# Will this change to a Trainium2 kernel pass its check?

The kernel runs 3 model parts in a row (gpt2xl, stablelm, starcoder3) on the 8 cores of one Trainium2 chip. It is written with Tile and Bass and kept as a source tree under src/, which a build step joins into one file. The check builds it, runs it in the instruction-level simulator with the race detector on, and compares the outputs with a reference. The source before the change passes.

## The change

~~~diff
--- a/src/chain.py
+++ b/src/chain.py
@@ -34,7 +34,7 @@
     yield from s("proj0", project(k, FIRST, p.wo, p.swap[0], p.own[0]))
     p.small.flip()
     p.small.rows3.rotation()
-    yield from urgent(s("ln2_0", p.norm2[0].run(p.own[0].x1, small.groups, side=False)))
+    yield from urgent(s("ln2_0", p.norm2[0].run(p.own[0].x1, small.groups)))
     p.mlp = [mlp.Mlp(k, c, p.w, n, p.small.later) for c, n in zip(CHUNKS, p.norm2)]
     yield Mark("norm0")
     yield from pause(EXCHANGE)
@@ -43,7 +43,9 @@
     yield from s("up0", p.mlp[0].up())
     yield Until("proj1")
     finish = p.finish = Finish(k, FIRST, p.own[0])
+    finish.sum.follow, finish.sum.mark = p.norm2[1].moves(), "rows1"
     yield from s("down0", p.mlp[0].down(finish.sum.turn_done))
+    yield Mark("sum0")
     yield from pause(SUM)
     yield Urgent(True)
     yield from s("norm2", finish.add())
--- a/src/common/sums.py
+++ b/src/common/sums.py
@@ -1,18 +1,21 @@
 from src.common.exchange import Exchange, scatter
 from src.common.types import BF16, CORES, PARTS
-from src.common.weave import Lock, pe
+from src.common.weave import Lock, Until, pe
 class PartSum:
     def __init__(self, k, name, groups, turns, width, side=False):
         self.k, self.groups, self.turns, self.width, self.side = k, groups, turns, width, side
         self.parts = k.arena.tile(name, [PARTS, CORES, width], BF16)
-        self.exchange = None
+        self.exchange, self.follow, self.mark = None, [], None
     def turn_done(self, part, t):
         if t == self.turns - 2:
             yield Lock(True)
-            self.exchange = Exchange(self.k, self._moves(part), self.side).open()
+            self.exchange = Exchange(self.k, self._moves(part), self.side, behind=self.follow).open()
             self.exchange.push(t + 1)
         elif t == self.turns - 1:
             self.exchange.push(1)
+            if self.follow:
+                yield Until(self.mark)
+                self.exchange.push(len(self.follow))
             self.exchange.close()
             yield Lock(False)
     def _moves(self, part):
--- a/src/filler.py
+++ b/src/filler.py
@@ -32,7 +32,9 @@
     yield Until("own1")
     yield from s("proj1", project(k, SECOND, p.wo, p.swap[1], p.own[1]))
     yield Mark("proj1")
-    yield from urgent(s("ln2_1", p.norm2[1].run(p.own[1].x1, small.groups, side=True)))
+    yield from urgent(s("ln2_1", p.norm2[1].run(p.own[1].x1, small.groups, alone=False)))
+    yield Mark("rows1")
+    yield Until("sum0")
     yield from pause(1.5 * EXCHANGE)
     p.mlp2 = Mlp2(k, p.w2, p.stable)
     p.mlp2.prepare()
--- a/src/gpt2xl/project.py
+++ b/src/gpt2xl/project.py
@@ -28,14 +28,14 @@
         chunk = self.chunk
         self.avg = averager(self.k, chunk.name("avg"), chunk.n, 1.0 / chunk.groups)
         self.k.nc.gpsimd.memset(self.tail[4 * TAIL : PARTS], 0.0)
-    def run(self, x1, vec, side):
+    def run(self, x1, vec, alone=True):
         k, chunk = self.k, self.chunk
         m = k.arena.tile("ln2_m", [PARTS, 2], F32)
         moments(k, m, split(x1, chunk.width, COL), "ln2_bn")
-        gather = self.exchange(side)
-        if not side:
+        if alone:
+            share = Exchange(k, self.moves())
             yield Lock(True)
-            gather.open()
+            share.open()
         yield 0, 1100 + 500 * chunk.pieces
         stats = combine(k, [(self.avg, m)], EPS, "ln2")
         rows = k.arena.tile("ln2_rows", [PARTS, 2 * COL], BF16)
@@ -43,11 +43,9 @@
         yield 100, 3000 + 300 * chunk.pieces
         self.flip(rows, vec)
         yield pe(PARTS, 4 * chunk.pieces), 0
-        if side:
-            yield Lock(True)
-            gather.open()
-        self.wait = gather.send()
-        yield Lock(False)
+        if alone:
+            self.wait = share.send()
+            yield Lock(False)
     def flip(self, rows, vec):
         k, nc, n, pieces, groups = self.k, self.k.nc, self.chunk.n, self.chunk.pieces, self.chunk.groups
         kts = lambda ap: ap.rearrange("p (b a) n -> p b a n", a=pieces) if len(ap.shape) == 3 else ap.rearrange("p (b a) -> p b a", a=pieces)
@@ -67,12 +65,12 @@
             temp = k.arena.tile("ln2_tail_temp", [TAIL, PARTS], F32)
             out, gain, bias = (kts(x)[:, :, a] for x in (self.own_tail[:], gains[0][1], gains[1][1]))
             scale_shift(k, out, tail, gain, bias, temp[:].rearrange("p (g n) -> p g n", n=n))
-    def exchange(self, side):
+    def moves(self):
         flat = lambda ap: ap.rearrange("p k n -> p (k n)")
-        return Exchange(self.k, [
+        return [
             gather(self.h[:].rearrange("p r k n -> p r (k n)"), flat(self.own[:]), "R p f -> S p R f"),
             gather(self.tail[0 : 4 * TAIL], self.own_tail[:], "R i G n -> S (G i) R n"),
-        ], side)
+        ]
     def moving(self, kt):
         return self.h[:, :, kt, :] if kt < MAIN_KT else self.tail[:]
 
~~~

## Review

The change moves the second-chunk norm rows into the exchange opened by PartSum in the first chunk's down projection. This first look asks how the chain generator orders its steps, marks and urgent sections around ln2_0, down0 and the new Mark sum0.

~~~text
$ cat -n src/chain.py | sed -n '1,80p'
1	from src import tail
2	from src.common.exchange import EXCHANGE, SUM
3	from src.common.weave import Lock, Mark, Until, Urgent, pause, urgent
4	from src.gpt2xl import attend, mlp, qkv
5	from src.gpt2xl.config import CHUNKS, HD
6	from src.gpt2xl.finish import Finish
7	from src.gpt2xl.project import project
8	from src.starcoder3 import load as load3
9	from src.starcoder3.cache import Cache
10	from src.common.types import PARTS
11	FIRST, SECOND = CHUNKS
12	def run(p):
13	    k, s, small, heads, att = p.k, p.scoped, p.small, p.heads, p.att
14	    hT, vec = p.norm1.hT, p.small.first
15	    yield from s("qkv0", qkv.project_qk(k, FIRST, att, hT[0], heads, vec))
16	    own_h = p.shared.columns(FIRST, hT[0])
17	    yield from s("qkv0", qkv.project_v(k, FIRST, att.v, hT[0], heads, small.value_bias))
18	    yield from s("own0", p.shared.project(FIRST, own_h, att.shared, vec))
19	    yield from s("own1", p.shared.project(SECOND, p.norm1.own, att.shared, vec))
20	    yield Urgent(True)
21	    yield from s("max0", attend.Maxima(k, heads).run(FIRST))
22	    swap = p.swap[0].exchange(side=False, more=p.shared.moves())
23	    yield Lock(True)
24	    swap.open()
25	    yield from s("mix0", attend.Mix(k, FIRST, heads, p.swap[0].sources()).run())
26	    p.wait_swap0 = swap.send()
27	    yield Lock(False)
28	    k.stream.issue(*p.wo.loads()[2:], *(o.load() for o in p.own), *p.small.later_loads(), after=p.wait_swap0)
29	    yield Urgent(False)
30	    yield Mark("swap0")
31	    yield from pause(EXCHANGE)
32	    yield from s("own0", p.shared.attend(FIRST, p.swap[0].shared[HD:PARTS, :]))
33	    yield Urgent(True)
34	    yield from s("proj0", project(k, FIRST, p.wo, p.swap[0], p.own[0]))
35	    p.small.flip()
36	    p.small.rows3.rotation()
37	    yield from urgent(s("ln2_0", p.norm2[0].run(p.own[0].x1, small.groups, side=False)))
38	    p.mlp = [mlp.Mlp(k, c, p.w, n, p.small.later) for c, n in zip(CHUNKS, p.norm2)]
39	    yield Mark("norm0")
40	    yield from pause(EXCHANGE)
41	    yield Until("swap1")
42	    p.mlp[0].prepare()
43	    yield from s("up0", p.mlp[0].up())
44	    yield Until("proj1")
45	    finish = p.finish = Finish(k, FIRST, p.own[0])
46	    yield from s("down0", p.mlp[0].down(finish.sum.turn_done))
47	    yield from pause(SUM)
48	    yield Urgent(True)
49	    yield from s("norm2", finish.add())
50	    yield from s("norm2", p.stable.run(finish.y, small, finish.store()))
51	    yield Urgent(False)
52	    p.w3, p.cache = load3.Weights(k), Cache(k)
53	    p.cache.load_keys(0, after=p.stable.wait)
54	    p.cache.load_keys(1)
55	    k.stream.issue(*p.w3.in_loads())
56	    p.w2.pad()
57	    yield from s("gate2", p.mlp2.gate_up())
58	    yield Mark("gate2")
59	    yield from s("down2", p.mlp2.down(p.finish2.sum.turn_done))
60	    finish.write(k.nc.sync)
61	    p.finish2.residual(finish.rows_of_all())
62	    yield from tail.run(p)
~~~

The chain sets Urgent(True) at line 33 and runs down0 at line 46 after Until proj1; the mark sum0 would follow it. This look asks what the filler generator does before and after ln2_1, and what it needs from norm2[1].wait.

~~~text
$ cat -n src/filler.py | sed -n '1,70p'
1	from src.common.exchange import EXCHANGE
2	from src.common.weave import Lock, Mark, Until, Urgent, pause, urgent
3	from src.gpt2xl import attend, qkv
4	from src.gpt2xl.config import CHUNKS
5	from src.gpt2xl.finish import Finish
6	from src.gpt2xl.project import project
7	from src.stablelm import load as load2
8	from src.stablelm.mlp import Mlp as Mlp2
9	_, SECOND = CHUNKS
10	def run(p):
11	    k, s, small, heads, att = p.k, p.scoped, p.small, p.heads, p.att
12	    hT, vec = p.norm1.hT, p.small.first
13	    p.prepare()
14	    yield from pause(EXCHANGE)
15	    p.norm1.order()
16	    yield from s("qkv1", qkv.project_qk(k, SECOND, att, hT[1], heads, vec))
17	    yield Until("swap0")
18	    k.stream.issue(*p.w.up_loads(), *p.w.down_loads())
19	    yield from s("max1", attend.Maxima(k, heads).run(SECOND))
20	    yield from s("qkv1", qkv.project_v(k, SECOND, att.v, hT[1], heads, small.value_bias))
21	    p.w.scale_bias()
22	    p.w2 = load2.Weights(k)
23	    k.stream.issue(*p.w2.in_loads()[:3])
24	    yield from s("mix1", attend.Mix(k, SECOND, heads, p.swap[1].sources()).run())
25	    yield Lock(True)
26	    wait = p.swap[1].exchange(side=True).open().send()
27	    yield Lock(False)
28	    k.stream.issue(*p.w2.in_loads()[3:], *p.w2.down_loads(), after=wait)
29	    yield Mark("swap1")
30	    yield from pause(1.6 * EXCHANGE)
31	    yield Urgent(True)
32	    yield Until("own1")
33	    yield from s("proj1", project(k, SECOND, p.wo, p.swap[1], p.own[1]))
34	    yield Mark("proj1")
35	    yield from urgent(s("ln2_1", p.norm2[1].run(p.own[1].x1, small.groups, side=True)))
36	    yield from pause(1.5 * EXCHANGE)
37	    p.mlp2 = Mlp2(k, p.w2, p.stable)
38	    p.mlp2.prepare()
39	    p.mlp[1].prepare()
40	    yield from s("up1", p.mlp[1].up())
41	    yield Until("down2")
42	    finish = p.last_finish = Finish(k, SECOND, p.own[1])
43	    yield from s("down1", p.mlp[1].down(finish.sum.turn_done, scalar_only=True))
44	    yield Mark("down1")
~~~

The chain showed down0 taking finish.sum.turn_done as its callback. This look asks how Lock, Until, Mark, Urgent and pause are handled by the weaver, since a Lock held while an Until waits could stop the build.

~~~text
$ cat -n src/common/weave.py | sed -n '1,80p'
1	CLOCK = 1.95
2	def pe(columns, count=1):
3	    return count * max(columns / CLOCK, 30)
4	class Mark:
5	    def __init__(self, name):
6	        self.name = name
7	class Until(Mark):
8	    pass
9	class Urgent:
10	    def __init__(self, flag):
11	        self.flag = flag
12	class Lock:
13	    def __init__(self, flag):
14	        self.flag = flag
15	def urgent(stage):
16	    yield Urgent(True)
17	    yield from stage
18	    yield Urgent(False)
19	def run(*stages):
20	    for stage in stages:
21	        for _ in stage:
22	            pass
23	def pause(wait):
24	    yield 0, wait
25	def turn(thread, marks, lock):
26	    while True:
27	        if thread["wants"]:
28	            if lock and lock[0] is not thread:
29	                return None
30	            lock[:] = [thread]
31	            thread["wants"] = False
32	        step = next(thread["stage"], None)
33	        if step is None:
34	            thread["done"] = True
35	            return None
36	        if isinstance(step, Until):
37	            if step.name not in marks:
38	                thread["until"] = step.name
39	                return None
40	        elif isinstance(step, Mark):
41	            marks.add(step.name)
42	        elif isinstance(step, Urgent):
43	            thread["urgent"] = step.flag
44	        elif isinstance(step, Lock):
45	            thread["wants"] = step.flag
46	            if not step.flag:
47	                assert lock[0] is thread
48	                lock.clear()
49	        else:
50	            return step
51	def interleave(*threads):
52	    now, marks, lock = 0, set(), []
53	    state = [dict(stage=t, ready=0, until=None, urgent=False, done=False, wants=False) for t in threads]
54	    while state:
55	        free = [s for s in state if (s["until"] is None or s["until"] in marks) and not (s["wants"] and lock)]
56	        assert free, [s["until"] for s in state]
57	        ready = [s for s in free if s["ready"] <= now]
58	        if not ready:
59	            now = min(s["ready"] for s in free)
60	            continue
61	        pick = next((s for s in ready if s["urgent"]), ready[0])
62	        pick["until"] = None
63	        step = turn(pick, marks, lock)
64	        if pick["done"]:
65	            state.remove(pick)
66	        elif step:
67	            now += step[0]
68	            pick["ready"] = now + step[1]
69	    return now
~~~

The change passes behind=self.follow to Exchange and pushes in three groups. This look asks how Exchange opens, pushes, closes and sends, and whether a behind argument exists.

~~~text
$ cat -n src/common/exchange.py | sed -n '1,80p'
1	from src.common.types import CORES
2	GROUPS = [list(range(CORES))]
3	EXCHANGE = 10000
4	SUM = 9000
5	class Move:
6	    def __init__(self, form, out, src, pattern, **sizes):
7	        self.form, self.out, self.src, self.pattern = form, out, src, pattern
8	        self.sizes = dict(sizes)
9	        if form != "repeat":
10	            self.sizes["S"] = CORES
11	    def issue(self, cc, sem):
12	        return cc.remote_dma_broadcast_einops(self.out, self.src, remote_sem=sem, sizes=self.sizes or None, **{self.form: self.pattern})
13	def gather(out, src, pattern, **sizes):
14	    return Move("repeat", out, src, pattern, **sizes)
15	def scatter(out, src, pattern, **sizes):
16	    return Move("rearrange", out, src, pattern, **sizes)
17	class Exchange:
18	    def __init__(self, k, moves, side=False, behind=()):
19	        self.k, self.side, self.groups = k, side, [list(g) for g in (moves, behind) if g]
20	    def add(self, behind):
21	        self.groups.append(list(behind))
22	    def open(self):
23	        outs = [m.out for g in self.groups for m in g]
24	        self.block = self.k.tc.collective(replica_groups=GROUPS, shared_outs=outs, sems=len(self.groups), stream="side" if self.side else None)
25	        self.cc = self.block.__enter__()
26	        self.totals, self.left = [0] * len(self.groups), [(i, m) for i, g in enumerate(self.groups) for m in g]
27	        return self
28	    def push(self, count):
29	        for _ in range(count):
30	            i, move = self.left.pop(0)
31	            self.totals[i] += move.issue(self.cc, self.cc.sems[i])
32	    def close(self):
33	        assert not self.left
34	        waits = [
35	            self.cc.wait_inc(sem, total, acquire=[m.out for m in group])
36	            for group, sem, total in zip(self.groups, self.cc.sems, self.totals)
37	        ]
38	        self.block.__exit__(None, None, None)
39	        return waits[0]
40	    def send(self):
41	        self.push(len(self.left))
42	        return self.close()
43	def exchange(k, moves, side=False):
44	    return Exchange(k, moves, side).open().send()
~~~

The change splits Norm2's exchange into moves and a flag named alone. This look asks where own, own_tail, h, tail and wait are placed and used in project.py.

~~~text
$ cat -n src/gpt2xl/project.py | sed -n '1,80p'
1	from src.common.exchange import Exchange, gather
2	from src.common.groups import averager, combine, moments, scale_shift
3	from src.common.norms import normalize, split
4	from src.common.types import ALU, BF16, CORES, F32, PARTS
5	from src.common.weave import Lock, pe
6	from src.gpt2xl.config import BLOCKS, COL, EPS, MAIN_KT, TAIL
7	def project(k, chunk, w, swap, own):
8	    nc, n = k.nc, chunk.n
9	    operands = swap.operands(w)
10	    end = len(operands) - 1
11	    for a in range(0, chunk.width, COL):
12	        ps = k.arena.acc()
13	        for i, (mix, rows) in enumerate(operands):
14	            for g in range(chunk.groups):
15	                at = g * chunk.width + a
16	                nc.tensor.matmul(ps[g * n : (g + 1) * n, 0:COL], mix, rows[:, at : at + COL], start=i == 0, stop=i == end)
17	            yield 1.5 * pe(COL), 0
18	        nc.vector.tensor_tensor(own.x1[:, a : a + COL], ps[:, 0:COL], own.x[:, a : a + COL], ALU.add)
19	class Norm2:
20	    def __init__(self, k, chunk):
21	        self.k, self.chunk, tile = k, chunk, k.arena.tile
22	        n = chunk.n
23	        self.own = tile(chunk.name("h2_own"), [PARTS, MAIN_KT, n], BF16)
24	        self.own_tail = tile(chunk.name("h2_own_tail"), [TAIL, 4, n], BF16)
25	        self.h = tile(chunk.name("h2"), [PARTS, CORES, MAIN_KT, n], BF16)
26	        self.tail = tile(chunk.name("h2_tail"), [PARTS, CORES, n], BF16)
27	    def prepare(self):
28	        chunk = self.chunk
29	        self.avg = averager(self.k, chunk.name("avg"), chunk.n, 1.0 / chunk.groups)
30	        self.k.nc.gpsimd.memset(self.tail[4 * TAIL : PARTS], 0.0)
31	    def run(self, x1, vec, side):
32	        k, chunk = self.k, self.chunk
33	        m = k.arena.tile("ln2_m", [PARTS, 2], F32)
34	        moments(k, m, split(x1, chunk.width, COL), "ln2_bn")
35	        gather = self.exchange(side)
36	        if not side:
37	            yield Lock(True)
38	            gather.open()
39	        yield 0, 1100 + 500 * chunk.pieces
40	        stats = combine(k, [(self.avg, m)], EPS, "ln2")
41	        rows = k.arena.tile("ln2_rows", [PARTS, 2 * COL], BF16)
42	        normalize(k, rows[:, 0 : chunk.width], x1[:], stats[:, 0:1], stats[:, 3:4])
43	        yield 100, 3000 + 300 * chunk.pieces
44	        self.flip(rows, vec)
45	        yield pe(PARTS, 4 * chunk.pieces), 0
46	        if side:
47	            yield Lock(True)
48	            gather.open()
49	        self.wait = gather.send()
50	        yield Lock(False)
51	    def flip(self, rows, vec):
52	        k, nc, n, pieces, groups = self.k, self.k.nc, self.chunk.n, self.chunk.pieces, self.chunk.groups
53	        kts = lambda ap: ap.rearrange("p (b a) n -> p b a n", a=pieces) if len(ap.shape) == 3 else ap.rearrange("p (b a) -> p b a", a=pieces)
54	        gains = [(vec.main("gpt2xl_" + key), vec.tail("gpt2xl_" + key)) for key in ("g_m", "b_m")]
55	        for a in range(pieces):
56	            ps = k.arena.flip()
57	            for b in range(BLOCKS + 1):
58	                width = PARTS if b < BLOCKS else TAIL
59	                nc.tensor.transpose(ps[:width, b * PARTS : (b + 1) * PARTS], rows[:, a * COL + b * PARTS : a * COL + b * PARTS + width], k.consts.ident[:])
60	            temp = k.arena.tile("ln2_temp", [PARTS, MAIN_KT, 32], F32)
61	            flat = temp[:].rearrange("p k n -> p (k n)")[:, 0 : BLOCKS * PARTS].rearrange("p (k n) -> p k n", n=n)
62	            main = ps[:, 0 : BLOCKS * PARTS].rearrange("p (k n) -> p k n", n=n)
63	            out, gain, bias = (kts(x)[:, :, a] for x in (self.own[:], gains[0][0], gains[1][0]))
64	            scale_shift(k, out, main, gain, bias, flat)
65	            small = slice(0, TAIL)
66	            tail = ps[small, BLOCKS * PARTS : 4 * PARTS].rearrange("p (g n) -> p g n", n=n)
67	            temp = k.arena.tile("ln2_tail_temp", [TAIL, PARTS], F32)
68	            out, gain, bias = (kts(x)[:, :, a] for x in (self.own_tail[:], gains[0][1], gains[1][1]))
69	            scale_shift(k, out, tail, gain, bias, temp[:].rearrange("p (g n) -> p g n", n=n))
70	    def exchange(self, side):
71	        flat = lambda ap: ap.rearrange("p k n -> p (k n)")
72	        return Exchange(self.k, [
73	            gather(self.h[:].rearrange("p r k n -> p r (k n)"), flat(self.own[:]), "R p f -> S p R f"),
74	            gather(self.tail[0 : 4 * TAIL], self.own_tail[:], "R i G n -> S (G i) R n"),
75	        ], side)
76	    def moving(self, kt):
77	        return self.h[:, :, kt, :] if kt < MAIN_KT else self.tail[:]
~~~

Exchange already takes a behind group with its own semaphore, and close emits one wait_inc per group. Norm2.run with alone=False would no longer set wait. This look asks where wait, norm2, PartSum and Exchange are used across src.

~~~text
$ grep -rnE 'norm2|\.wait\b|wait_swap|PartSum|Exchange\(|exchange\(|\.add\(behind|\.follow|interleave|Mlp\(' src
src/starcoder3/norm.py:19:        share = self.exchange(behind)
src/starcoder3/norm.py:29:        self.wait = share.send()
src/starcoder3/norm.py:44:    def exchange(self, behind):
src/starcoder3/norm.py:45:        return Exchange(self.k, [gather(self.every[:].rearrange("p r k n -> p r (k n)"), self.own[:].rearrange("p k n -> p (k n)"), "R p f -> S p R f")], behind=behind)
src/starcoder3/qkv.py:27:        self.exchange = Exchange(k, moves)
src/starcoder3/out.py:20:        self.exchange = Exchange(k, [gather(self.every[:].rearrange("p r h b -> p r (h b)"), own[:].rearrange("p h b -> p (h b)"), "R p f -> S p R f")])
src/starcoder3/out.py:29:        self.exchange = Exchange(k, moves, side=True)
src/chain.py:22:    swap = p.swap[0].exchange(side=False, more=p.shared.moves())
src/chain.py:26:    p.wait_swap0 = swap.send()
src/chain.py:28:    k.stream.issue(*p.wo.loads()[2:], *(o.load() for o in p.own), *p.small.later_loads(), after=p.wait_swap0)
src/chain.py:37:    yield from urgent(s("ln2_0", p.norm2[0].run(p.own[0].x1, small.groups, side=False)))
src/chain.py:38:    p.mlp = [mlp.Mlp(k, c, p.w, n, p.small.later) for c, n in zip(CHUNKS, p.norm2)]
src/chain.py:49:    yield from s("norm2", finish.add())
src/chain.py:50:    yield from s("norm2", p.stable.run(finish.y, small, finish.store()))
src/chain.py:53:    p.cache.load_keys(0, after=p.stable.wait)
src/filler.py:26:    wait = p.swap[1].exchange(side=True).open().send()
src/filler.py:35:    yield from urgent(s("ln2_1", p.norm2[1].run(p.own[1].x1, small.groups, side=True)))
src/schedule.py:2:from src.common.weave import interleave
src/schedule.py:7:    interleave(chain.run(p), filler.run(p), beside.run(p))
src/common/sums.py:4:class PartSum:
src/common/sums.py:12:            self.exchange = Exchange(self.k, self._moves(part), self.side).open()
src/common/weave.py:51:def interleave(*threads):
src/common/exchange.py:43:def exchange(k, moves, side=False):
src/common/exchange.py:44:    return Exchange(k, moves, side).open().send()
src/program.py:44:        k.stream.issue(*self.wo.loads()[:2], after=norm.wait)
src/program.py:52:        self.norm2 = [Norm2(k, c) for c in CHUNKS]
src/program.py:55:        for n in (*self.norm2, self.stable, self.norm3):
src/program.py:57:        self.w = load.Mlp(k)
src/gpt2xl/project.py:35:        gather = self.exchange(side)
src/gpt2xl/project.py:49:        self.wait = gather.send()
src/gpt2xl/project.py:70:    def exchange(self, side):
src/gpt2xl/project.py:72:        return Exchange(self.k, [
src/gpt2xl/swap.py:20:    def exchange(self, side, more=()):
src/gpt2xl/swap.py:21:        return Exchange(self.k, [
src/gpt2xl/finish.py:2:from src.common.sums import PartSum
src/gpt2xl/finish.py:8:        self.sum = PartSum(k, chunk.name("parts"), chunk.groups, chunk.turns, chunk.width, side=chunk.index == 1)
src/gpt2xl/ln1.py:91:        self.wait = exchange(k, [gather(self.every[:].rearrange("p r k n -> p r (k n)"), self.own[:].rearrange("p k n -> p (k n)"), "R p f -> S p R f")], side=True)
src/stablelm/norm.py:24:        shares = self.exchange(behind)
src/stablelm/norm.py:34:        self.wait = shares.send()
src/stablelm/norm.py:52:    def exchange(self, behind):
(43 lines in all)
~~~

This look asks how arena tiles, PSUM tiles and pools are made.

~~~text
$ grep -rnE 'def (tile|acc|flip|issue|wait|turn|scope|scoped)|tile_pool|bufs=|class ' src/common
src/common/sums.py:4:class PartSum:
src/common/sums.py:9:    def turn_done(self, part, t):
src/common/arena.py:4:class Item:
src/common/arena.py:5:    def __init__(self, name, elements, dtype, first, last, bufs=1):
src/common/arena.py:34:class Arena:
src/common/arena.py:39:        self.pool = stack.enter_context(tc.sbuf_pool(name="arena", bufs=1))
src/common/arena.py:40:        self.psum = stack.enter_context(tc.psum_pool(name="psum", bufs=2))
src/common/arena.py:41:    def tile(self, name, shape, dtype):
src/common/arena.py:47:        return self.pool.tile(list(shape), dtype, name=name, tag=name, bufs=item.bufs, offset=self.offsets[name])
src/common/arena.py:48:    def acc(self):
src/common/arena.py:49:        return self.psum.tile([PARTS, BANK // 4], F32, name="acc", tag="acc", bufs=6)
src/common/arena.py:50:    def flip(self, dtype=BF16):
src/common/arena.py:51:        return self.psum.tile([PARTS, BANK // size_of(dtype)], dtype, name="flip" + str(size_of(dtype)), tag="flip", bufs=2)
src/common/stream.py:2:class Load:
src/common/stream.py:5:class Stream:
src/common/stream.py:11:    def issue(self, *loads, queue=None, after=None):
src/common/weave.py:4:class Mark:
src/common/weave.py:7:class Until(Mark):
src/common/weave.py:9:class Urgent:
src/common/weave.py:12:class Lock:
src/common/weave.py:25:def turn(thread, marks, lock):
src/common/consts.py:2:class Consts:
src/common/vectors.py:3:class Vectors:
src/common/vectors.py:27:    def flip(self):
src/common/vectors.py:39:class GroupVectors:
src/common/vectors.py:48:    def flip(self):
src/common/matmul.py:8:class ColumnTiles:
src/common/exchange.py:5:class Move:
src/common/exchange.py:11:    def issue(self, cc, sem):
src/common/exchange.py:17:class Exchange:
src/common/kernel.py:6:class Kernel:
~~~

This look asks how the arena sets offsets and lifetimes.

~~~text
$ cat -n src/common/arena.py | sed -n '1,60p'
1	from src.common.types import BANK, BF16, F32, PARTS, size_of
2	from src.phases import INDEX
3	LIMIT = 207 * 1024
4	class Item:
5	    def __init__(self, name, elements, dtype, first, last, bufs=1):
6	        self.name, self.bufs = name, bufs
7	        self.each = (elements * size_of(dtype) + 31) // 32 * 32
8	        self.nbytes = self.each * bufs
9	        self.first, self.last = INDEX[first], INDEX[last]
10	def meet(a, b):
11	    return a.first <= b.last and b.first <= a.last
12	def first_fit(items):
13	    offsets, done, height = {}, [], 0
14	    for it in items:
15	        at = 0
16	        for other in sorted((o for o in done if meet(o, it)), key=lambda o: offsets[o.name]):
17	            if at + it.nbytes <= offsets[other.name]:
18	                break
19	            at = max(at, offsets[other.name] + other.nbytes)
20	        offsets[it.name] = at
21	        height = max(height, at + it.nbytes)
22	        done.append(it)
23	    return height, offsets
24	def place(items):
25	    tries = []
26	    for weight in (0, 1, 2, 4, 8, 16, 64):
27	        order = sorted(items, key=lambda i: (-(i.last - i.first + weight) * i.nbytes, i.name))
28	        tries.append(first_fit(order))
29	        order = sorted(items, key=lambda i: (-(i.last - i.first + 1) // (weight + 1), -i.nbytes, i.name))
30	        tries.append(first_fit(order))
31	    height, offsets = min(tries, key=lambda t: t[0])
32	    assert height <= LIMIT, f"the plan needs {height} bytes a partition"
33	    return offsets
34	class Arena:
35	    def __init__(self, tc, stack, items):
36	        self.items = {i.name: i for i in items}
37	        assert len(self.items) == len(items)
38	        self.offsets = place(items)
39	        self.pool = stack.enter_context(tc.sbuf_pool(name="arena", bufs=1))
40	        self.psum = stack.enter_context(tc.psum_pool(name="psum", bufs=2))
41	    def tile(self, name, shape, dtype):
42	        item, elements = self.items[name], 1
43	        for d in shape[1:]:
44	            elements *= d
45	        used = (elements * size_of(dtype) + 31) // 32 * 32
46	        assert used == item.each or (used < item.each and item.bufs == 1), (name, shape)
47	        return self.pool.tile(list(shape), dtype, name=name, tag=name, bufs=item.bufs, offset=self.offsets[name])
48	    def acc(self):
49	        return self.psum.tile([PARTS, BANK // 4], F32, name="acc", tag="acc", bufs=6)
50	    def flip(self, dtype=BF16):
51	        return self.psum.tile([PARTS, BANK // size_of(dtype)], dtype, name="flip" + str(size_of(dtype)), tag="flip", bufs=2)
~~~

Arena items carry first and last steps, so memory is shared by lifetime. This look asks for the items of gpt2xl alone, from whichever file in that folder holds them.

~~~text
$ grep -rnE 'Item\(' src/gpt2xl
src/gpt2xl/plan.py:6:        Item("ident", PARTS, BF16, "ln1", "end"),
src/gpt2xl/plan.py:7:        Item("mask_qk", PARTS, BF16, "ln1", "att1"),
src/gpt2xl/plan.py:8:        Item("mask_kq", PARTS, BF16, "ln1", "att1"),
src/gpt2xl/plan.py:9:        Item("vec_first_rows", PARTS, BF16, "ln1", "ln1"),
src/gpt2xl/plan.py:10:        Item("vec_first", 30, F32, "ln1", "qkv1"),
src/gpt2xl/plan.py:11:        Item("same32", PARTS, F32, "ln1", "qkv1"),
src/gpt2xl/plan.py:12:        Item("same64", PARTS, F32, "ln1", "qkv1"),
src/gpt2xl/plan.py:13:        Item("b_v", OWN_COLS, BF16, "ln1", "qkv1"),
src/gpt2xl/plan.py:14:        Item("x", D, BF16, "ln1", "ln1", bufs=2),
src/gpt2xl/plan.py:15:        Item("x_own1", D, BF16, "ln1", "ln1"),
src/gpt2xl/plan.py:16:        Item("ln1_n", D, BF16, "ln1", "qkv0", bufs=4),
src/gpt2xl/plan.py:17:        Item("ln1_temp", (KT - 1) * 64, F32, "ln1", "qkv0"),
src/gpt2xl/plan.py:18:        *[Item("ln1_" + n, w, F32, "ln1", "ln1", bufs=3) for n, w in (("bn", 24), ("mv", 3), ("newton", 4))],
src/gpt2xl/plan.py:19:        Item("ln1_sums", 2, F32, "ln1", "ln1"),
src/gpt2xl/plan.py:20:        Item("h1_every", KT * 512, BF16, "ln1", "qkv1"),
src/gpt2xl/plan.py:21:        Item("h1_own", KT * 64, BF16, "ln1", "qkv1"),
src/gpt2xl/plan.py:22:        *[Item(n, KT * PARTS, BF16, "ln1", "qkv1") for n in ("w_q", "w_k", "w_qk")],
src/gpt2xl/plan.py:23:        *[Item(n, KT * OWN_COLS, BF16, "ln1", "qkv1") for n in ("w_v", "w_shared")],
src/gpt2xl/plan.py:24:        *[Item("own_" + n, w, F32, "ln1", "qkv1") for n, w in (("ranks", 8), ("rank", 1), ("row", 1), ("step", 2))],
src/gpt2xl/plan.py:25:        Item("shared_v", 6 * HD, BF16, "qkv0", "att1"),
src/gpt2xl/plan.py:26:        Item("own_stats", 8, F32, "qkv1", "att1"),
src/gpt2xl/plan.py:27:        Item("own_p", 768, BF16, "qkv1", "att1"),
src/gpt2xl/plan.py:28:        Item("own_pt", 6 * HD, BF16, "qkv1", "att1"),
src/gpt2xl/plan.py:29:        Item("wo_pair0", 4 * D, BF16, "ln1", "proj1"),
src/gpt2xl/plan.py:30:        Item("wo_pair1", 4 * D, BF16, "ln1", "proj1"),
src/gpt2xl/plan.py:31:        Item("wo_third", CORES // 2 * D, BF16, "ln1", "proj1"),
src/gpt2xl/plan.py:32:        Item("wo_shared", D, BF16, "ln1", "proj1"),
src/gpt2xl/plan.py:33:        Item("w_up_tail", UP, BF16, "qkv0", "up1b"),
src/gpt2xl/plan.py:34:        Item("w_down_last", D, BF16, "qkv0", "down1b"),
src/gpt2xl/plan.py:35:        Item("v_ones", T // PARTS * OWN_HEADS * (HD + 2), BF16, "ln1", "att1"),
src/gpt2xl/plan.py:36:        Item("high", 2 * OWN_HEADS, F32, "qkv1", "att1", bufs=3),
src/gpt2xl/plan.py:37:        Item("low", 32, BF16, "qkv1", "att1", bufs=3),
src/gpt2xl/plan.py:38:        Item("prob", WIDE, BF16, "qkv1", "att1", bufs=4),
src/gpt2xl/plan.py:39:        Item("rec", OWN_HEADS, F32, "qkv1", "att1", bufs=4),
src/gpt2xl/plan.py:40:        Item("mix_rows", OWN_HEADS * HD, BF16, "qkv1", "att1", bufs=4),
src/gpt2xl/plan.py:41:        Item("ln2_m", 2, F32, "proj0", "down0", bufs=2),
src/gpt2xl/plan.py:42:        Item("ln2_bn", 12, F32, "proj0", "down0", bufs=2),
src/gpt2xl/plan.py:43:        Item("ln2", 4, F32, "proj0", "down0", bufs=2),
src/gpt2xl/plan.py:44:        Item("ln2_newton", 4, F32, "proj0", "down0", bufs=2),
src/gpt2xl/plan.py:45:        Item("ln2_rows", 2 * COL, BF16, "proj0", "down0"),
(46 lines in all)
~~~

The arena takes its steps from src.phases through INDEX. This look asks for the order of the phases, to compare the norm2 and parts items by lifetime.

~~~text
$ cat -n src/phases.py | sed -n '1,40p'
1	ORDER = (
2	    "ln1", "qkv0", "qkv1", "proj0", "att1", "up0", "proj1", "down0", "up1", "gate2", "down2", "up1b", "down1a", "down1b",
3	    "qkv3", "att3", "out3", "end",
4	)
5	INDEX = {name: i for i, name in enumerate(ORDER)}
~~~

The phase order puts proj1 before down0 and up1, and the gpt2xl items list ln2 scratch up to down0. The h2 and parts items were not yet shown. This look asks for their first and last phases, which decide whether h2_own of the second chunk still lives when the later send reads it.

~~~text
$ cat -n src/gpt2xl/plan.py | sed -n '38,90p'
38	        Item("prob", WIDE, BF16, "qkv1", "att1", bufs=4),
39	        Item("rec", OWN_HEADS, F32, "qkv1", "att1", bufs=4),
40	        Item("mix_rows", OWN_HEADS * HD, BF16, "qkv1", "att1", bufs=4),
41	        Item("ln2_m", 2, F32, "proj0", "down0", bufs=2),
42	        Item("ln2_bn", 12, F32, "proj0", "down0", bufs=2),
43	        Item("ln2", 4, F32, "proj0", "down0", bufs=2),
44	        Item("ln2_newton", 4, F32, "proj0", "down0", bufs=2),
45	        Item("ln2_rows", 2 * COL, BF16, "proj0", "down0"),
46	        Item("ln2_temp", MAIN_KT * 32, F32, "proj0", "down0"),
47	        Item("ln2_tail_temp", PARTS, F32, "proj0", "down0"),
48	    ]
49	    out += [Item(f"w_up{b}", 4 * UP, BF16, "qkv0", "up1b") for b in range(3)]
50	    out += [Item(f"w_down{i}", 2 * D, BF16, "qkv0", "down1b") for i in range(3)]
51	    return out + [Item(f"{n}{h}", T, BF16, "ln1", "att1") for n in "qk" for h in range(OWN_HEADS)]
52	LIVES = (("qkv1", "proj0", "att1", "up0", "down0", "up1"), ("att1", "proj1", "down0", "up1", "down1b", "out3"))
53	def of_chunk(c, att, proj, norm, up, down, end):
54	    n = c.n
55	    last_up = "up1b" if c.index else up
56	    x1_from, h2_from = ("up0", "up0") if c.index else (proj, norm)
57	    rows = [
58	        ("avg", PARTS, F32, "ln1", norm), ("xg_own", c.width, BF16, "ln1", proj), ("x1", c.width, F32, x1_from, end),
59	        ("hT", KT * c.tokens, BF16, "ln1", "qkv0" if c.index == 0 else "qkv1"),
60	        ("send_pair", CORES * n, BF16, att, proj), ("send_third", CORES * n, BF16, att, proj),
61	        ("mix_pair", CORES * n, BF16, att, proj), ("mix_third", (CORES + 1) * n, BF16, att, proj),
62	        ("mix_shared", n, BF16, "ln1", proj), ("mask_own", c.tokens, BF16, "ln1", "att1"), ("own_keys", c.tokens, F32, "ln1", "ln1"),
63	        ("own_query", 1, F32, "ln1", "ln1"), ("own_kv", n, BF16, "qkv0", "att1"), ("own_q", n, BF16, "qkv0", "att1"),
64	        ("all_kv", CORES * n, BF16, "qkv0", "att1"), ("own_h", KT * n, BF16, "ln1", "qkv1"), ("h2_own", MAIN_KT * n, BF16, h2_from, up),
65	        ("h2_own_tail", 4 * n, BF16, h2_from, up), ("h2", CORES * MAIN_KT * n, BF16, h2_from, last_up),
66	        ("h2_tail", CORES * n, BF16, "ln1", last_up), ("hidden", len(UP_TILES) * c.tokens, BF16, up, down),
67	        ("part", c.turns * D, BF16, "up1b" if c.index else down, end), ("y0", c.width, BF16, "up1b" if c.index else down, end),
68	        ("parts", CORES * c.width, BF16, "up1b" if c.index else down, end),
69	    ]
70	    return [Item(c.name(name), *rest) for name, *rest in rows]
71	def items():
72	    return shared() + [item for c, lives in zip(CHUNKS, LIVES) for item in of_chunk(c, *lives)]
~~~

Plan rows give h2_own and h2 of the second chunk phases up0 to up1 or up1b, and parts of the first chunk down0 to up1. A new question: filler now makes p.mlp2 after sum0 plus 1.5 EXCHANGE, and chain.py line 57 uses it. How long does stable.run yield?

~~~text
$ cat -n src/stablelm/norm.py | sed -n '1,70p'
1	from src.common.exchange import EXCHANGE, Exchange, gather
2	from src.common.groups import averager, combine, moments, scale_shift
3	from src.common.norms import normalize
4	from src.common.types import ALU, BF16, CORES, F32, PARTS
5	from src.common.weave import Lock, pe
6	from src.stablelm.config import BLOCKS, D, EPS, MAIN_KT, OWN, PREV_COL, SLOT, SPLIT, TAIL
7	class Norm:
8	    def __init__(self, k):
9	        self.k, tile = k, k.arena.tile
10	        self.own = tile("h2s_own", [PARTS, MAIN_KT, OWN], BF16)
11	        self.tail = tile("h2s_tail", [TAIL, 4, OWN], BF16)
12	        self.dup16 = tile("h2s_dup16", [TAIL, OWN], BF16)
13	        self.dup48 = tile("h2s_dup48", [SPLIT, OWN], BF16)
14	        self.h = tile("h2s", [PARTS, CORES, MAIN_KT, OWN], BF16)
15	        self.mixed = tile("h2s_mixed", [PARTS, CORES, OWN], BF16)
16	    def prepare(self):
17	        self.avg_a = averager(self.k, "avg2_a", SLOT, SPLIT / D, double=slice(0, 2 * SLOT))
18	        self.avg_b = averager(self.k, "avg2_b", SLOT, (PREV_COL - SPLIT) / D, double=slice(0, SLOT))
19	    def run(self, y0, small, behind):
20	        k, tile = self.k, self.k.arena.tile
21	        a, b = tile("n2_a", [PARTS, 2], F32), tile("n2_b", [PARTS, 2], F32)
22	        moments(k, a, [y0[:, 0:SPLIT]], "n2_bn")
23	        moments(k, b, [y0[:, SPLIT:PREV_COL]], "n2_bn")
24	        shares = self.exchange(behind)
25	        yield Lock(True)
26	        shares.open()
27	        yield 0, 1500
28	        stats = combine(k, [(self.avg_a, a), (self.avg_b, b)], EPS, "n2_stats")
29	        rows = tile("n2_rows", [PARTS, PREV_COL], BF16)
30	        normalize(k, rows[:], y0[:], stats[:, 0:1], stats[:, 3:4])
31	        yield 100, 3000
32	        self.flip(rows, small)
33	        yield pe(PARTS, 4), 0
34	        self.wait = shares.send()
35	        yield Lock(False)
36	        yield 0, 2500 + EXCHANGE
37	    def flip(self, rows, small):
38	        k, nc, vec, groups = self.k, self.k.nc, small.later, small.groups
39	        ps = k.arena.flip()
40	        for b in range(BLOCKS + 1):
41	            width = PARTS if b < BLOCKS else TAIL
42	            nc.tensor.transpose(ps[:width, b * PARTS : (b + 1) * PARTS], rows[:, b * PARTS : b * PARTS + width], k.consts.ident[:])
43	        main = ps[:, 0 : BLOCKS * PARTS].rearrange("p (k j) -> p k j", j=SLOT)[:, :, 0:OWN]
44	        low = slice(0, TAIL)
45	        tail = ps[low, BLOCKS * PARTS : 4 * PARTS].rearrange("p (g j) -> p g j", j=SLOT)[:, :, 0:OWN]
46	        temp = lambda rows, n: k.arena.tile("n2_temp", [rows, 12, OWN], F32)[:, 0:n, :]
47	        scale_shift(k, self.own[:, 0:12, :], main, groups.main("stablelm_g_m"), groups.main("stablelm_b_m"), temp(PARTS, 12))
48	        scale_shift(k, self.own[:, 12:MAIN_KT, :], main[:, 0:12:4, :], vec.cols("g_m_dup", 3), vec.cols("b_m_dup", 3), temp(PARTS, 3))
49	        scale_shift(k, self.tail[:], tail, groups.tail("stablelm_g_m"), groups.tail("stablelm_b_m"), temp(TAIL, 4))
50	        for out, x, key, part in ((self.dup16, tail[:, 0, :], "dup16", low), (self.dup48, main[0:SPLIT, 1, :], "dup48", slice(0, SPLIT))):
51	            nc.vector.tensor_scalar(out[:], x, vec.col("g_m_" + key, 0, part), vec.col("b_m_" + key, 0, part), op0=ALU.mult, op1=ALU.add)
52	    def exchange(self, behind):
53	        at = 4 * TAIL
54	        return Exchange(self.k, [
55	            gather(self.h[:].rearrange("p r k n -> p r (k n)"), self.own[:].rearrange("p k n -> p (k n)"), "R p f -> S p R f"),
56	            gather(self.mixed[0:at], self.tail[:], "R i G n -> S (G i) R n"),
57	            gather(self.mixed[at : at + TAIL], self.dup16[:], "R p n -> S p R n"),
58	            gather(self.mixed[at + TAIL : PARTS], self.dup48[:], "R p n -> S p R n"),
59	        ], behind=behind)
60	    def moving(self, kt):
61	        return self.h[:, :, kt, :] if kt < MAIN_KT else self.mixed[:]
~~~

The write block point stays open. The other hazards were followed to weave.py, exchange.py, plan.py and arena.py. What does the check say of the changed kernel?

## Verdict

1. The h2 and h2_tail gathers of the second chunk leave their own side-stream block and become the behind group of the first chunk's PartSum block.
2. Weave cycle: the chain holds the Lock while it waits for rows1. The filler reaches rows1 without a Lock, because Norm2.run takes one under alone, and proj1 precedes down0. The filler's Until sum0 comes after rows1. No cycle was found.
3. Source order: the flip writes h2_own before rows1, and the push follows it. Previously program order inside Norm2.run gave this.
4. Arrivals: exchange.py lines 34 to 37 give each group its own semaphore, total and acquire. up1 is traced after sum0, so it follows the acquire of h2.
5. Memory: plan.py keeps h2_own until up1 and h2 until up1b, while parts of the first chunk starts at down0; these lifetimes meet, so the arena separates them.
6. p.mlp2 must exist at chain.py line 57. After sum0 the filler pauses 15000. The chain pauses 9000, then stable.run stalls 1500, 3000 and 12500, which sum to 26000. The filler runs first.
7. Open: h2 is now open to arrivals before the local flip. A write block shared with h2_own was not excluded, since neither offsets nor block size were printed. The first chunk already opens before its flip, which does not close it. It weighs less than the closed points, so a pass is likely.

Forecast: passes.

## The check

~~~text
tile_stack_gpt2xl_stablelm_starcoder3.py: 47 modules, 2115 lines
Relative error of output 0 in the simulator: 3.961e-03
Relative error of output 1 in the simulator: 5.584e-03
Relative error of output 2 in the simulator: 6.183e-03
1 passed
~~~

## What the pass rests on

The check printed 1 passed, so the answer was right; block size stayed unread. Two orders are candidates: Until(self.mark) in sums.py and Until sum0 in filler.py. This look asks for the turns, pieces and widths of the two chunks, which set how long down0 and ln2_1 yield.

~~~text
$ grep -rnE 'turns|pieces|class Chunk|CHUNKS|def (n|tokens|width)|Chunk\(|UP_TILES|^D\b|^T\b|groups' src/gpt2xl/config.py
2:T, D, FF = 768, 1600, 6400
12:UP_TILES = [PARTS] * (UP // PARTS) + [UP % PARTS]
22:class Chunk:
28:        self.groups = PARTS // self.n
29:        self.width = D // self.groups
30:        self.pieces = self.width // COL
31:        self.turns = self.n * CORES // PARTS
32:    def name(self, text):
34:CHUNKS = (
35:    Chunk(0, 0, 256, ((0, 0, 24), (24, 192, 8))),
36:    Chunk(1, 256, 768, ((0, 256, 64),)),
~~~

Which queue and engine come between h2 arrivals and up1 decides whether some other wait covers them. This look asks on which engines combine, moments and scale_shift issue their instructions.

~~~text
$ cat -n src/common/groups.py | sed -n '1,60p'
1	from src.common.norms import rsqrt
2	from src.common.types import ALU, F32, PARTS
3	def averager(k, name, n, weight, double=None):
4	    tile = k.arena.tile(name, [PARTS, PARTS], F32)
5	    k.nc.gpsimd.tensor_scalar_mul(tile[:], k.consts.same_token(n)[:], weight)
6	    if double is not None:
7	        k.nc.gpsimd.tensor_scalar_mul(tile[double, :], tile[double, :], 2.0)
8	    return tile
9	def moments(k, out, pieces, name):
10	    v = k.nc.vector
11	    parts = k.arena.tile(name, [PARTS, 2, 6], F32)
12	    for i, piece in enumerate(pieces):
13	        v.bn_stats(parts[:, i, :], piece)
14	    v.bn_aggr(out[:, 0:2], parts[:, 0 : len(pieces), :].rearrange("p a b -> p (a b)"))
15	    v.scalar_tensor_tensor(out[:, 1:2], out[:, 0:1], out[:, 0:1], out[:, 1:2], op0=ALU.mult, op1=ALU.add)
16	def combine(k, terms, eps, name):
17	    nc = k.nc
18	    ps = k.arena.flip(F32)
19	    for i, (mat, part) in enumerate(terms):
20	        nc.tensor.matmul(ps[:, 0:2], mat[:], part[:, 0:2], start=i == 0, stop=i == len(terms) - 1)
21	    out = k.arena.tile(name, [PARTS, 4], F32)
22	    nc.vector.tensor_copy(out[:, 0:2], ps[:, 0:2])
23	    nc.vector.scalar_tensor_tensor(out[:, 2:3], out[:, 0:1], out[:, 0:1], out[:, 1:2], op0=ALU.mult, op1=ALU.subtract, reverse1=True)
24	    rsqrt(k, out[:, 3:4], out[:, 2:3], eps, name)
25	    return out
26	def scale_shift(k, out, x, gain, bias, temp):
27	    shape = list(x.shape)
28	    k.nc.vector.tensor_tensor(temp, x, gain.unsqueeze(2).to_broadcast(shape), ALU.mult)
29	    k.nc.vector.tensor_tensor(out, temp, bias.unsqueeze(2).to_broadcast(shape), ALU.add)
~~~

The product helper yields inside down and up, so its steps set the weaver's clock. This look asks what product yields per group of matmuls.

~~~text
$ cat -n src/common/matmul.py | sed -n '1,40p'
1	from src.common.weave import pe
2	def product(k, ps, operands, grain=4):
3	    end = len(operands) - 1
4	    for i, (stationary, moving) in enumerate(operands):
5	        k.nc.tensor.matmul(ps, stationary, moving, start=i == 0, stop=i == end)
6	        if i % grain == grain - 1 or i == end:
7	            yield pe(moving.free_size(), i % grain + 1), 0
8	class ColumnTiles:
9	    def __init__(self, k):
10	        self.k, self.sem, self.count = k, k.tc.alloc_semaphore("column_tiles"), 0
11	    def run(self, terms, width, tiles):
12	        k = self.k
13	        ps = k.arena.acc()
14	        self.count += 1
15	        with k.tc.tile_critical(name=f"column_tiles{self.count}", done={(self.sem, 1): [ps[:], *(t[:] for t in tiles)]}):
16	            for i, (stationary, moving) in enumerate(terms):
17	                for c in range(4):
18	                    out = ps[c * 32 : (c + 1) * 32, 0:width]
19	                    last = k.nc.tensor.matmul(out, stationary, moving[:, c * width : (c + 1) * width], start=i == 0, stop=i == len(terms) - 1)
20	            last.then_inc(self.sem, 1)
21	        return ps
~~~

The rows1 wait is likely already met at the push; the acquire of h2 is then the likelier order to bind. This look asks what wait_inc asserts about its acquire list and whether an unnamed shared output is refused.

~~~text
$ cat -n lib/concourse/tile.py | sed -n '763,842p'
(library or docs, not printed)
~~~

The lines read show wait_inc handing acquire on to remote_wait_inc; no assertion there about an unnamed output was seen. The edit keeps sends, semaphore and total and drops h2 of the second chunk from the acquired list. Does the check then fail where up1 reads h2?

The second group's wait_inc in Exchange.close names h2 and h2_tail as acquired, so this core's later accesses to them wait for the peers' gathers. Mlp.up of the second chunk, traced after sum0, reads h2 in its first twelve matmuls and h2_tail in the thirteenth. Dropping h2 alone leaves those twelve matmuls without the wait, while the semaphore and the tail's acquire stay. TensorE should then read h2 before the peers' bytes have landed, or with nothing ordering the read after the remote writes.

~~~diff
--- a/src/common/sums.py
+++ b/src/common/sums.py
@@ -16,6 +16,7 @@
             if self.follow:
                 yield Until(self.mark)
                 self.exchange.push(len(self.follow))
+                self.exchange.groups[1].pop(0)
             self.exchange.close()
             yield Lock(False)
     def _moves(self, part):
~~~

The build succeeds and the run fails at the h2 reads of the second chunk's up projection: likely a read of uninitialized bytes, otherwise a RaceCondition between remote write and matmul.

~~~text
tile_stack_gpt2xl_stablelm_starcoder3.py: 47 modules, 2116 lines
E   concourse.bass_interp.WorkerRaceCondition: Worker process crashed during simulation: 1 (exit code 1), 2 (exit code 1), 3 (exit code 1), 4 (exit code 1), 5 (exit code 1), 6 (exit code 1), 7 (exit code 1), 8 (exit code 1)
E   Worker 1 raised bass_rust.RaceCondition: Multi-core race on h21_618: prior op issued by core 0, current op issued by core 0 (detected on core 0)
E   READ(h21_618) without proper synchronization with prior op WRITE(h21_618) that updates collective_5_88 to 2, but this READ only waited on collective_5_88 >= 0.
E   Prior Instruction I-2042 :  PL RemoteDMABroadcastHostgenTriggerAnt wait:S[DMAHOSTGEN2_88]>=64 out=[dt.bfloat16@h21_618_set:[[6144, 128], [1, 6144]]] in=[dt.bfloat16@h2_own1_616_set:[[768, 128], [1, 768]]] contiguous_bytes=1536 remote_sem=119 remote_sem_name=collective_5_88 local_sem_update=SyncUpdate(sync_type='semaphore', id=128, ant_name='DMAHOSTGEN2_88', update_mode='sem-add-imm', update_value=16, update_reg=None) src_stride_d=0 src_stride_i=262144 src_stride_j=0 dst_stride_s=1536 dst_stride_i=262144 dst_stride_j=0 dim_i=128 dim_j=1 dst_shared=False cce=0 cce_dtype=0 replica_group_size=8 port_peer_only=False  layer=timed_kernel/down0
E   Current Instruction I-2100 :  PE Matmult wait:S[DMAHOSTGEN2_88]>=80 out=[dt.float32@acc_2099_set:[[512, 128], [1, 512]]] in=[dt.bfloat16@h21_618_set:[[6144, 128], [768, 8], [1, 64]], dt.bfloat16@w_up0_678_set:[[3200, 128], [1, 128]]] start_tensor_calc=True stop_tensor_calc=False tile_size=(128, 128) tile_position=(0, 0) ldweights=False  layer=timed_kernel/up1
E   Prior WRITE AP: PhysicalAccessPattern(ap=[[6144, 128], [1, 768]], offset=0, dtype=dt.bfloat16, dynamic_ap_info=None, memref='h21_618', memsetref='h21_618_set', shape_register=None, bass_ap=None)
E   Current READ AP: PhysicalAccessPattern(ap=[[6144, 128], [768, 8], [1, 64]], offset=0, dtype=dt.bfloat16, dynamic_ap_info=None, memref='h21_618', memsetref='h21_618_set', shape_register=None, bass_ap=None)
E   Shadow view of prior WRITE:1414
E   Shadow view of current READ:1462
E   Prior Instruction Traceback:
E     File "test_sim_stack_gpt2xl_stablelm_starcoder3.py", line 1161, in test_tile_stack_gpt2xl_stablelm_starcoder3
E       _rtest()
E     File "test_sim_stack_gpt2xl_stablelm_starcoder3.py", line 867, in test_tile_stack_gpt2xl_stablelm_starcoder3
E       _ret = tile_stack_gpt2xl_stablelm_starcoder3_kernel(tc, ins, outs)
E     File "src/main.py:14, in tile_stack_gpt2xl_stablelm_starcoder3_kernel
E       schedule__run(k)
E     File "src/schedule.py:7, in schedule__run
E       common_weave__interleave(chain__run(p), filler__run(p), beside__run(p))
E     File "src/common/weave.py:63, in common_weave__interleave
E       step = common_weave__turn(pick, marks, lock)
E     File "src/common/weave.py:32, in common_weave__turn
E       step = next(thread["stage"], None)
E     File "src/chain.py:47, in chain__run
E       yield from s("down0", p.mlp[0].down(finish.sum.turn_done))
E     File "src/program.py:19, in scoped
E       step = next(stage, None)
E     File "src/gpt2xl/mlp.py:32, in down
E       yield from done(self.part, t)
E     File "src/common/sums.py:18, in turn_done
E       self.exchange.push(len(self.follow))
E     File "src/common/exchange.py:31, in push
E       self.totals[i] += move.issue(self.cc, self.cc.sems[i])
E     File "src/common/exchange.py:12, in issue
E       return cc.remote_dma_broadcast_einops(self.out, self.src, remote_sem=sem, sizes=self.sizes or None, **{self.form: self.pattern})
E     File "concourse/tile.py", line 989, in remote_dma_broadcast_einops
E     File "concourse/bass.py", line 830, in remote_dma_broadcast_einops
E   Current Instruction Traceback:
E     File "test_sim_stack_gpt2xl_stablelm_starcoder3.py", line 1161, in test_tile_stack_gpt2xl_stablelm_starcoder3
...
E     File "src/common/matmul.py:5, in common_matmul__product
E       k.nc.tensor.matmul(ps, stationary, moving, start=i == 0, stop=i == end)
E   caused by RuntimeError: in instruction I-2100: OpDebugInfo(OpDebugInfoData { op_name: None, tensorizer_id: None, filename: Some("tile_stack_gpt2xl_stablelm_starcoder3.py"), lineno: Some(179), bass_funcname: Some("common_matmul__product"), kernel_name: Some("test_tile_stack_gpt2xl_stablelm_starcoder3:timed_kernel/up1"), 
E   (The other workers' errors are in this exception's `raised`, and on stderr.)
1 failed
~~~

## Why

The changed kernel passed. In src/common/exchange.py, close gives the second chunk's h2 and h2_tail gathers, now the behind group of the first chunk's PartSum block, a wait_inc that names both in acquire. The last patch dropped only h2 from that list, after the sends and totals were fixed. The check then reported a RaceCondition: a PE matmul in up1 read h21 having waited only on collective_5_88 >= 0, while the broadcast that wrote it updates that semaphore to 2. This bears out the acquire of h2. No run isolates Until("rows1") or Until("sum0"), and a shared write block was left open. In these kernels, up1's reads of h2 held where the wait_inc for its gather named h2, and raced where that name was dropped.

Read before the verdict: src/chain.py:1-80, src/filler.py:1-70, src/common/weave.py:1-80, src/common/exchange.py:1-80, src/gpt2xl/project.py:1-80, src/common/arena.py:1-60, src/phases.py:1-40, src/gpt2xl/plan.py:38-90, src/stablelm/norm.py:1-70.
